# Will this change to a Trainium2 kernel pass its check?

The kernel runs 4 model parts in a row (aimv2, gmlpb, mamba370, rnnt) on the 8 cores of one Trainium2 chip. It is written with Tile and Bass and kept as a source tree under src/, which a build step joins into one file. The check builds it, runs it in the instruction-level simulator with the race detector on, and compares the outputs with a reference. The source before the change passes.

## The change

~~~diff
--- a/src/aimv2/attention.py
+++ b/src/aimv2/attention.py
@@ -105,7 +105,7 @@
         columns = vectors.turn(k, k.bank[1:3])
         lane, c = turned[2]
         lane.hold(nc.tensor, c)
-        warm(k, k.bank[3], 7)
+        warm(k, k.bank[3], 5)
         finished(k, "goff", *added[2:])
         finished(k, ["wsum", "wdiag", "prow"], (k.pe, counts[3]))
         finished(k, "wposT", *turned[2:])
--- a/src/aimv2/dense.py
+++ b/src/aimv2/dense.py
@@ -8,7 +8,7 @@
 from src.gmlpb.loads import constants
 from src.gmlpb.position import Turn, pad
 from src.mamba370 import weights
-ISSUE = {1: "down01", 2: "win1", 4: "win2", 5: "win0"}
+ISSUE = {1: "down01", 2: "win1", 4: "win2", 5: "down11"}
 def dense(k):
     nc = k.nc
     with section(k, "aimv2_dense"):
@@ -47,37 +47,33 @@
         k.act(nc.scalar.activation(k["hf"][:], k["spread"][:, vectors.A_LOG], ACT.Exp))
         copied[0].hold(nc.tensor, copied[1])
         k.dve.hold(nc.tensor, ready[-2])
-        pieces = [(k.bank[0], slice(0, 384)), (k.bank[4], slice(384, 512))]
+        pieces = [(k.bank[6], slice(0, 384)), (k.bank[4], slice(384, 512))]
         counts = [first_sums(k, 0, bank, cols=cols, late=(gate_up.GROUPS[-1][0], ready[-1])) for bank, cols in pieces]
-        sums = gate_up.later(k, 0, (k.bank[1], k.bank[2]))
-        ready = dense_in.norm_in(k, [(lambda i=i, p=p: first_out(k, 0, *p, counts[i]), p[1]) for i, p in enumerate(pieces)], k.bank[4])
-        k.stream.issue("down10")
-        nc.scalar.preload_act_table_set(GELU)
-        left = gate_up.later_out(k, 0, (k.bank[1], k.bank[2]), sums)
         k.io[0].hold(nc.tensor, rows)
         k.io[0].hold(nc.vector, rows)
-        done = dense_in.second_half(k, ready, [k.bank[b] for b in (0, 4, 1)], left)
+        seconds = [k.bank[b] for b in (5, 7, 0)]
+        dense_in.open_second(k, seconds)
+        ready = dense_in.norm_in(k, [(lambda i=i, p=p: first_out(k, 0, *p, counts[i]), p[1]) for i, p in enumerate(pieces)], k.bank[4])
+        nc.scalar.preload_act_table_set(GELU)
+        done = dense_in.second_half(k, ready, seconds)
         nc.scalar.preload_act_table_set(LN_EXP)
         c = dense_in.norm_second(k, done)
         ready = dense_in.rstd_second(k, c)
         send = dense_in.scale_second(k, ready)
         finished(k, "gvn", (k.dve, send))
         nc.scalar.preload_act_table_set(GELU)
-        banks = [k.bank[b] for b in (3, 6, 7)]
-        k.act.hold(nc.tensor, done[0])
+        banks = [k.bank[b] for b in (3, 1, 2)]
         counts = dense_in.first_half(k, banks)
-        k.pe.hold(nc.sync, counts[-1])
-        k.stream.issue("down11")
-        k.act.hold(nc.tensor, done[2])
-        turn.tiles(k.bank[0:2], 2)
-        sums = gate_up.later(k, 1, (k.bank[2], k.bank[4]))
-        dense_in.gelu_first(k, counts, banks)
-        gelued = k.act.n
+        k.act.hold(nc.tensor, done[1])
+        turn.tiles(seconds[0:2], 2)
+        sums = gate_up.later(k, 0, (k.bank[6], k.bank[4]))
+        gelued = list(dense_in.gelu_first(k, counts, banks))
         for _ in range(2):
             turned = turn.copy(nc.vector, k.dve)
-        end = gate_up.later_out(k, 1, (k.bank[2], k.bank[4]), sums)
+        end = gate_up.later_out(k, 0, (k.bank[6], k.bank[4]), sums)
         finished(k, "wposT", turned)
-        finished(k, ["bank0", "bank1"], turned)
-        finished(k, "bank2", (k.dve, end))
-        finished(k, "bank3", (k.act, gelued))
+        for b, c in zip((0, 3, 1, 2), [done[2], *gelued]):
+            finished(k, f"bank{b}", (k.act, c))
+        finished(k, ["bank4", "bank6"], (k.dve, end))
+        finished(k, ["bank5", "bank7"], turned)
 
--- a/src/aimv2/gate_up.py
+++ b/src/aimv2/gate_up.py
@@ -1,10 +1,10 @@
 from src.common.dims import ABC, ACT, ALU, D, OWN
 from src.common.lanes import Ring
 AHEAD = [(0, 3), (3, 3)]
-WHOLE = [(6, 2)]
-PART = [(8, 5), (13, 5), (18, 4)]
+WHOLE = [(6, 2), (8, 2), (10, 2)]
+PART = [(12, 5), (17, 5)]
 GROUPS = AHEAD + WHOLE + PART
-LATER = [(8, 4), (12, 5), (17, 5)]
+LATER = PART
 FIRST, LAST, ALL = (0, ABC), (ABC, D), (0, OWN)
 def _weight(k, which, f):
     if f < 20:
@@ -57,8 +57,8 @@
     sg_read = {}
     for g, (f0, cnt) in enumerate(GROUPS):
         pair = banks.take(nc.tensor)
-        tokens, width = (FIRST, OWN) if g < 2 else (ALL, OWN) if g < 3 else (FIRST, ABC)
-        read = _sums(k, pair, (f0, cnt), tokens, width, g < 3)
+        tokens, width = (FIRST, OWN) if g < 2 else (ALL, OWN) if g < 5 else (FIRST, ABC)
+        read = _sums(k, pair, (f0, cnt), tokens, width, g < 5)
         sg = k[f"sg{g % 2}"][:].rearrange("p i t -> p (i t)")[:, 0:width * cnt].rearrange("p (i t) -> p i t", t=width)
         view = [p[:, 0:width * cnt].rearrange("p (i t) -> p i t", t=width) for p in pair]
         k.pe.hold(nc.scalar, read[0])
--- a/src/aimv2/project.py
+++ b/src/aimv2/project.py
@@ -39,8 +39,9 @@
         view, c = flip(k, bank, k["h2_1"][:], 128, 4)
         k.pe.hold(nc.vector, c)
         gain = column(k, "aimv2_g_m", 8)
-        for t in range(8):
-            last = nc.vector.tensor_scalar(k["h2T"][:, t, ABC:ABC + D], view[:, t % 4, D * (t // 4):D * (t // 4) + D], gain[:, t:t + 1], None, ALU.mult)
+        for n in range(2):
+            tiles = slice(4 * n, 4 * n + 4)
+            last = nc.vector.tensor_tensor(k["h2T"][:, tiles, ABC:ABC + D], view[:, :, D * n:D * n + D], gain[:, tiles].unsqueeze(2).to_broadcast([128, 4, D]), ALU.mult)
         return k.dve, k.dve(last)
     def root(self):
         k, nc, dve, st = self.k, self.k.nc, self.k.dve, self.k["stats2"]
@@ -58,9 +59,11 @@
             k.dve.hold(nc.tensor, self.scaled[n])
             view, c = flip(k, banks[n], k["h2_0"][:, 512 * n:512 * n + 512], ABC, 4)
             k.pe.hold(engine, c)
-            for t in range(4):
-                to, g = k["h2T"][:, 4 * n + t, 0:ABC], gain[:, 4 * n + t:4 * n + t + 1]
-                last = engine.activation(to, view[:, t], ACT.Copy, scale=g) if engine is nc.scalar else engine.tensor_scalar(to, view[:, t], g, None, ALU.mult)
+            if engine is nc.vector:
+                last = engine.tensor_tensor(k["h2T"][:, 4:8, 0:ABC], view, gain[:, 4:8].unsqueeze(2).to_broadcast([128, 4, ABC]), ALU.mult)
+            else:
+                for t in range(4):
+                    last = engine.activation(k["h2T"][:, t, 0:ABC], view[:, t], ACT.Copy, scale=gain[:, t:t + 1])
             out.append((lane, lane(last)))
         return out
 
--- a/src/gmlpb/dense_in.py
+++ b/src/gmlpb/dense_in.py
@@ -19,20 +19,20 @@
     dve.hold(nc.tensor, c)
     view, c = flip(k, bank, xn[:], ABC, 4)
     return flip_out(k, k["ghT"][:], view, c, column(k, "gmlpb_g_a0", 8))
-def second_half(k, ready, banks, free):
+def open_second(k, banks):
+    for j in range(3):
+        k.nc.tensor.matmul(banks[j][0:ABC, :], k["ones"][32:33, 0:ABC], k["brow"][32:33, 512 * j:512 * j + 512], start=True, stop=False)
+def second_half(k, ready, banks):
     nc, pe, act = k.nc, k.pe, k.act
     done = []
     for j in range(3):
         ps = banks[j]
         (name, c0, n), = _weight(k, HALF + 512 * j, 512)
         k.stream.ready(nc.tensor, name)
-        if j == 2:
-            k.dve.hold(nc.tensor, free)
         for kt in range(4):
             k.dve.hold(nc.tensor, ready - 3 + kt)
-            nc.tensor.matmul(ps[0:ABC, :], k["ghT"][:, kt, :], k[name][:, kt, c0:c0 + n], start=kt == 0, stop=False)
-        c = pe(nc.tensor.matmul(ps[0:ABC, :], k["ones"][32:33, 0:ABC], k["brow"][32:33, 512 * j:512 * j + 512], start=False, stop=True))
-        pe.hold(nc.scalar, c)
+            last = nc.tensor.matmul(ps[0:ABC, :], k["ghT"][:, kt, :], k[name][:, kt, c0:c0 + n], start=False, stop=kt == 3)
+        pe.hold(nc.scalar, pe(last))
         done.append(act(nc.scalar.activation(k["gv"][:, 512 * j:512 * j + 512], ps[0:ABC, :], ACT.Gelu_apprx_tanh)))
     return done
 def norm_second(k, done):
@@ -65,5 +65,5 @@
         k.pe.hold(k.nc.scalar, counts[g])
         for i in range(cnt):
             last = k.nc.scalar.activation(k["uT"][:, u0 + i, :], banks[g][:, ABC * i:ABC * i + ABC], ACT.Gelu_apprx_tanh, bias=k["ucols"][:, u0 + i:u0 + i + 1])
-        k.act(last)
+        yield k.act(last)
 
--- a/src/gmlpb/dense_out.py
+++ b/src/gmlpb/dense_out.py
@@ -1,9 +1,10 @@
 from src.aimv2 import gate_up
-from src.aimv2.down import first_out, release, rest_out, rest_sums
+from src.aimv2.down import first_out, release
 from src.common.dims import ABC, ALU, LN_EXP
-from src.common.pe import Feed, warm
+from src.common.pe import warm
 from src.common.section import behind, finished, section
 from src.mamba370.own import norm_in, turned
+from src.rnnt import drive, loop
 def dense_out(k):
     nc, pe, dve = k.nc, k.pe, k.dve
     with section(k, "gmlpb_out"):
@@ -26,14 +27,14 @@
             for t in range(4 * g, 4 * g + 4):
                 mm = nc.tensor.matmul(k.bank[5][0:ABC, :], prod[:, t, :], k[f"wout{t // 6}"][:, t % 6, :], start=False, stop=t == 11)
         c = pe(mm)
-        multiplied = gate_up.later_mul(k, 2, k.bank[0:2])
+        multiplied = gate_up.later_mul(k, 1, (k.bank[0], k.bank[3]))
         finished(k, "hid", (dve, multiplied))
         for h in range(2):
             k.stream.release(f"wout{h}", pe, c)
         pe.hold(nc.vector, c)
         added = dve(nc.vector.tensor_tensor(y[:], k.bank[5][0:ABC, :], k["y0_0"][:, 0:512], ALU.add))
         finished(k, "y1", (dve, added))
-        k.first.take(8)
+        k.first.take(9)
         sent = norm_in(k, added, k.bank[6])
         finished(k, "send4", (dve, sent))
         dve.hold(nc.tensor, multiplied)
@@ -41,15 +42,13 @@
         finished(k, "y1T", (k.act, copied))
         k.first.drain()
         summed = pe.n
-        rest = Feed(rest_sums(k, k.bank[0], 0, 8))
-        rest.drain()
         first_out(k, 1, k.bank[7], count=summed)
-        summed = pe.n
+        state = loop.first(k, k.bank[3])
+        drive.bias_columns(k)
         release(k, 0)
         last = warm(k, k.bank[4], 1, 64)
         k.pool(nc.gpsimd.memset(k["pre"][:, :, 0:4], 0.0))
-        rest_out(k, k.bank[0], summed, "x1_1")
-        finished(k, ["bank0", "bank1", "bank5", "bank6", "bank7"], (pe, summed), (dve, dve.n), (k.act, copied))
+        finished(k, ["bank0", "bank1", "bank3", "bank5", "bank6", "bank7"], (pe, summed), (dve, dve.n), (k.act, copied))
         finished(k, "bank4", (pe, last))
         behind(k)
 
--- a/src/gmlpb/spatial.py
+++ b/src/gmlpb/spatial.py
@@ -5,6 +5,7 @@
 from src.common.section import behind, finished, section
 from src.gmlpb.config import parts
 from src.mamba370.weights import tap_diagonals
+BANKS = (0, 3, 1, 2)
 def spatial(k):
     nc, pe = k.nc, k.pe
     with section(k, "gmlpb_spatial"):
@@ -12,7 +13,7 @@
         copied, started = [], False
         for q in range(2):
             for th in range(2):
-                ps = k.bank[2 * q + th]
+                ps = k.bank[BANKS[2 * q + th]]
                 for c in range(8):
                     for rows, cols in parts(q):
                         mm = nc.tensor.matmul(ps[rows, 0:384], recv[:, c, cols], wposT[:, c, 384 * th:384 * th + 384], start=c == 0, stop=c == 7)
@@ -25,15 +26,16 @@
                 copied.append((k.dve, k.dve(nc.vector.scalar_tensor_tensor(k[f"send3_{q}"][:, 4 * th:4 * th + 4, :], out, k["ucols"][:, 12 + q:13 + q], off, ALU.mult, ALU.add))))
         for q in range(2):
             finished(k, f"send3_{q}", copied[2 * q + 1])
-        for b in range(2, 4):
-            finished(k, f"bank{b}", copied[b])
+        for i in range(2, 4):
+            finished(k, f"bank{BANKS[i]}", copied[i])
         behind(k)
         k.dve.hold(nc.vector)
         tap_diagonals(k)
         k.dve.hold(nc.tensor, copied[1][1])
-        sums = gate_up.later(k, 2, k.bank[0:2])
-        gate_up.later_tanh(k, 2, k.bank[0], sums[0])
+        pair = (k.bank[0], k.bank[3])
+        sums = gate_up.later(k, 1, pair)
+        gate_up.later_tanh(k, 1, pair[0], sums[0])
         k.first = Feed(first_pieces(k, 1, k.bank[7]))
-        k.first.take(4)
+        k.first.take(3)
         finished(k, "bank7", (pe, sums[1]))
 
--- a/src/mamba370/partial.py
+++ b/src/mamba370/partial.py
@@ -14,13 +14,12 @@
         for f in range(2):
             last = g.tensor_scalar(k["mwos"][:, f], k["mwos"][:, f], column(k, "own_g_o", 2)[:, f:f + 1], None, ALU.mult)
         self.s.mark("wo", k.pool, last)
-    def product(self, t):
+    def product(self, t, f):
         k, s, nc = self.k, self.s, self.k.nc
         number, reader = BANKS[t]
         s.need(nc.tensor, "wo", reader)
-        for f in range(2):
-            s.need(nc.tensor, f"F{f}")
-            last = nc.tensor.matmul(k.bank[number][:], k["mwos"][:, f, 128 * t:128 * t + 128], k[f"send5_{f}"][:].rearrange("p c l -> p (c l)"), start=f == 0, stop=f == 1)
+        s.need(nc.tensor, f"F{f}")
+        last = nc.tensor.matmul(k.bank[number][:], k["mwos"][:, f, 128 * t:128 * t + 128], k[f"send5_{f}"][:].rearrange("p c l -> p (c l)"), start=f == 0, stop=f == 1)
         s.mark(f"Y{t}", k.pe, last)
     def out(self, t, engine, lane):
         k, s = self.k, self.s
--- a/src/mamba370/sequence.py
+++ b/src/mamba370/sequence.py
@@ -1,6 +1,5 @@
 from src.common.dims import LN_EXP
 from src.common.lanes import Steps
-from src.common.pe import warm
 from src.common.section import behind, finished, section
 from src.mamba370 import link, steps
 from src.mamba370.mix import Mix
@@ -87,12 +86,12 @@
         mix.finish(0)
         nc.scalar.preload_act_table_set(LN_EXP)
         mix.join(3)
-        s.need(nc.tensor, "behind")
-        warm(k, bank[0], 4)
+        for t in range(4):
+            part.product(t, 0)
         mix.product(3)
         mix.finish(1)
         for t in range(4):
-            part.product(t)
+            part.product(t, 1)
             part.out(t, *(act if t % 2 else dve))
         for b, name in ((1, "Uz1"), (4, "F1"), (5, "X2"), (6, "X3")):
             finished(k, f"bank{b}", s.at[name])
--- a/src/rnnt/drive.py
+++ b/src/rnnt/drive.py
@@ -4,8 +4,7 @@
 GATES = (("r", 0, 4), ("n", 2, 5), ("z", 1, 6))
 def sums(k, bank):
     return k.bank[bank][:, 0:4 * A].rearrange("p (t a) -> p t a", t=4)
-def biases(k, ready):
-    k.dve.hold(k.nc.tensor, ready)
+def biases(k):
     for _, gate, bank in GATES:
         mm(k, sums(k, bank), k["ident"][:], k["rbias"][:, 4 * gate:4 * gate + 4].unsqueeze(2).to_broadcast([128, 4, A]), True)
 def bias_columns(k):
--- a/src/rnnt/last.py
+++ b/src/rnnt/last.py
@@ -5,14 +5,12 @@
 from src.mamba370 import own
 from src.rnnt import drive, loop, mlp
 LOADS = {0: "rup0", 2: "rup1", 4: "rdn0", 6: "rdn1"}
+REST = (2, 1, 1, 1, 1, 1, 1, 2, 0, 1)
 def last(k):
     nc = k.nc
     with section(k, "last"):
-        nc.scalar.preload_act_table_set(LN_EXP)
-        drive.bias_columns(k)
-        state = loop.first(k, k.bank[5])
-        drive.biases(k, state)
-        first_n = loop.early(k, state)
+        drive.biases(k)
+        first_n = loop.early(k)
         padded = k.pool(nc.gpsimd.memset(k["trC"][:], 0.0))
         gained = own.gained(k)
         product = Feed(own.w_out(k, gained, k.bank[2]))
@@ -23,7 +21,7 @@
         ready = own.add(k, scale, k.bank[2], k.pe.n, "y2T0")
         driven = drive.drive(k, ready)
         k.pool.hold(nc.vector, padded)
-        at, rest = {}, Feed(rest_sums(k, k.bank[0], 8, 22))
+        at, rest = {}, Feed(rest_sums(k, k.bank[0], 0, 22))
         def between(i):
             if i in LOADS:
                 k.pe.hold(nc.sync)
@@ -32,11 +30,10 @@
                 at["rows"] = own.rows(k, at.get("second", ready), k.bank[2], f"y2T{i // 4}")
             if i in (1, 2):
                 at["sums"] = own.add_up(k, i - 1, k.bank[3])
-            if i:
-                rest.take(1)
-            if i == 7:
+            rest.take(REST[i])
+            if i == 9:
                 at["rest"] = k.pe.n
-                release(k, 1, 2)
+                release(k, 0, 1, 2)
             if i == 8:
                 mlp.early(k, k.dve.n)
             if i == 9:
@@ -46,7 +43,7 @@
                 own.rows_out(k, at["rows"], k.bank[2], i // 4)
             if i == 2:
                 at["second"] = own.add(k, scale, k.bank[3], at["sums"], "y2T1")
-            if i == 7:
+            if i == 9:
                 rest_out(k, k.bank[0], at["rest"], "y0_1")
         end = loop.loop(k, driven, first_n, between, after)
         nc.scalar.preload_act_table_set(LN_EXP)
--- a/src/rnnt/loop.py
+++ b/src/rnnt/loop.py
@@ -21,8 +21,7 @@
     k.pe.hold(nc.vector, c)
     dve(nc.vector.tensor_copy(k["h0T"][:], view))
     return dve(nc.vector.tensor_copy(k["state0"][:], view))
-def early(k, ready):
-    k.dve.hold(k.nc.tensor, ready)
+def early(k):
     k.stream.ready(k.nc.tensor, "rback0", "rback1")
     return {bank: _back(k, bank, gate, k["h0T"], 0) for bank, gate in BACK}[N]
 def loop(k, driven, first_n, between, after):
--- a/src/rnnt/plan.py
+++ b/src/rnnt/plan.py
@@ -3,9 +3,9 @@
 from src.common.dims import BF16, F32, SEQ
 from src.rnnt.config import DIM
 PLAN = {
-    "rbias": (W + 44160, [128, 12], BF16),
-    "h0T": (W + 44192, [128, 4, SEQ], BF16),
-    **{n: (W + 44256 + 96 * i, [128, 4, SEQ], F32) for i, n in enumerate(("state0", "state1", "rg", "zg", "ng", "rn", "rn2", "gap", "part"))},
+    "rbias": (W + 46464, [128, 12], BF16),
+    "h0T": (W + 46496, [128, 4, SEQ], BF16),
+    **{n: (W + 46560 + 96 * i, [128, 4, SEQ], F32) for i, n in enumerate(("state0", "state1", "rg", "zg", "ng", "rn", "rn2", "gap", "part"))},
     "trC": (W + 53536, [128, 4, 64], BF16),
     "bmd": (CONST + 1664, [128, DIM], BF16),
     "x3": (W + 54048, [128, 4, 64], F32),
~~~

## Review

The change moves PSUM banks, weight groups, stream issues and the rnnt plan offsets. Which files does src/ hold?

~~~text
$ wc -l src/*
     1 src/NAME
    78 src/aimv2/attend.py
   118 src/aimv2/attention.py
     8 src/aimv2/config.py
    82 src/aimv2/dense.py
    40 src/aimv2/down.py
    73 src/aimv2/gate_up.py
    28 src/aimv2/loads.py
    44 src/aimv2/norm.py
    46 src/aimv2/plan.py
    65 src/aimv2/project.py
    43 src/aimv2/qkv.py
    40 src/aimv2/scores.py
   206 src/build.py
    19 src/common/arena.py
    40 src/common/consts.py
    10 src/common/dims.py
    22 src/common/exchange.py
    36 src/common/kit.py
    42 src/common/lanes.py
    15 src/common/norms.py
    38 src/common/outputs.py
    40 src/common/pe.py
    31 src/common/section.py
    44 src/common/stream.py
    67 src/common/vectors.py
     7 src/gmlpb/config.py
    68 src/gmlpb/dense_in.py
    54 src/gmlpb/dense_out.py
    30 src/gmlpb/loads.py
    29 src/gmlpb/offset.py
    26 src/gmlpb/plan.py
    30 src/gmlpb/position.py
    38 src/gmlpb/spatial.py
    26 src/main.py
     4 src/mamba370/config.py
    33 src/mamba370/link.py
    14 src/mamba370/loads.py
    52 src/mamba370/mix.py
    70 src/mamba370/own.py
    29 src/mamba370/partial.py
    52 src/mamba370/plan.py
    48 src/mamba370/project.py
   109 src/mamba370/sequence.py
    56 src/mamba370/steps.py
    26 src/mamba370/weights.py
     3 src/rnnt/config.py
    26 src/rnnt/drive.py
    55 src/rnnt/last.py
    12 src/rnnt/loads.py
    61 src/rnnt/loop.py
   100 src/rnnt/mlp.py
    22 src/rnnt/plan.py
    44 src/schedule.py
  2400 total
~~~

src/ holds 54 listed files of 2400 lines in total, with dense.py at 82 lines as the centre of the change. What does the old order of src/aimv2/dense.py look like, and which waits guard each bank there?

~~~text
$ cat -n src/aimv2/dense.py | sed -n '1,80p'
1	from src.aimv2 import gate_up
2	from src.aimv2.down import first_out, first_sums
3	from src.aimv2.project import Own
4	from src.common import vectors
5	from src.common.dims import ACT, GELU, LN_EXP, SILU
6	from src.common.section import finished, section
7	from src.gmlpb import dense_in
8	from src.gmlpb.loads import constants
9	from src.gmlpb.position import Turn, pad
10	from src.mamba370 import weights
11	ISSUE = {1: "down01", 2: "win1", 4: "win2", 5: "win0"}
12	def dense(k):
13	    nc = k.nc
14	    with section(k, "aimv2_dense"):
15	        own, turn = Own(k), Turn(k)
16	        k.stream.issue("wout0")
17	        rows = constants(k, k.io[0])
18	        own.last_sums()
19	        own.sums(0)
20	        own.last_root()
21	        c = own.sums(1)
22	        k.pe.hold(nc.sync, c)
23	        k.stream.issue("wpg")
24	        ready = [own.last_turn(k.bank[6])]
25	        own.root()
26	        turn.tiles(k.bank[4:6], 0)
27	        for lane, c in ready:
28	            lane.hold(nc.tensor, c)
29	        gate_up.ahead(k, 0, (k.bank[0], k.bank[1]))
30	        ready += own.turn((k.bank[7], k.bank[6]))
31	        gate_up.ahead(k, 1, (k.bank[2], k.bank[3]))
32	        k.stream.take(nc.vector)
33	        nc.scalar.preload_act_table_set(SILU)
34	        for _ in range(2):
35	            copied = turn.copy(nc.scalar, k.act)
36	        def behind(g):
37	            if g == 0:
38	                pad(k, nc.vector, k.dve, "wposT")
39	            if g in ISSUE:
40	                k.stream.issue(ISSUE[g])
41	            if g == 1:
42	                weights.halves(k)
43	            if 2 <= g <= 4:
44	                weights.fold(k, g - 2)
45	        ready = gate_up.gate_up(k, ready, behind)
46	        nc.scalar.preload_act_table_set(LN_EXP)
47	        k.act(nc.scalar.activation(k["hf"][:], k["spread"][:, vectors.A_LOG], ACT.Exp))
48	        copied[0].hold(nc.tensor, copied[1])
49	        k.dve.hold(nc.tensor, ready[-2])
50	        pieces = [(k.bank[0], slice(0, 384)), (k.bank[4], slice(384, 512))]
51	        counts = [first_sums(k, 0, bank, cols=cols, late=(gate_up.GROUPS[-1][0], ready[-1])) for bank, cols in pieces]
52	        sums = gate_up.later(k, 0, (k.bank[1], k.bank[2]))
53	        ready = dense_in.norm_in(k, [(lambda i=i, p=p: first_out(k, 0, *p, counts[i]), p[1]) for i, p in enumerate(pieces)], k.bank[4])
54	        k.stream.issue("down10")
55	        nc.scalar.preload_act_table_set(GELU)
56	        left = gate_up.later_out(k, 0, (k.bank[1], k.bank[2]), sums)
57	        k.io[0].hold(nc.tensor, rows)
58	        k.io[0].hold(nc.vector, rows)
59	        done = dense_in.second_half(k, ready, [k.bank[b] for b in (0, 4, 1)], left)
60	        nc.scalar.preload_act_table_set(LN_EXP)
61	        c = dense_in.norm_second(k, done)
62	        ready = dense_in.rstd_second(k, c)
63	        send = dense_in.scale_second(k, ready)
64	        finished(k, "gvn", (k.dve, send))
65	        nc.scalar.preload_act_table_set(GELU)
66	        banks = [k.bank[b] for b in (3, 6, 7)]
67	        k.act.hold(nc.tensor, done[0])
68	        counts = dense_in.first_half(k, banks)
69	        k.pe.hold(nc.sync, counts[-1])
70	        k.stream.issue("down11")
71	        k.act.hold(nc.tensor, done[2])
72	        turn.tiles(k.bank[0:2], 2)
73	        sums = gate_up.later(k, 1, (k.bank[2], k.bank[4]))
74	        dense_in.gelu_first(k, counts, banks)
75	        gelued = k.act.n
76	        for _ in range(2):
77	            turned = turn.copy(nc.vector, k.dve)
78	        end = gate_up.later_out(k, 1, (k.bank[2], k.bank[4]), sums)
79	        finished(k, "wposT", turned)
80	        finished(k, ["bank0", "bank1"], turned)
~~~

The file list gives src/aimv2/gate_up.py 73 lines, and the change makes LATER equal PART there. How do later, later_tanh and later_mul index groups, and how do their weights and sg tiles wait?

~~~text
$ cat -n src/aimv2/gate_up.py | sed -n '1,73p'
1	from src.common.dims import ABC, ACT, ALU, D, OWN
2	from src.common.lanes import Ring
3	AHEAD = [(0, 3), (3, 3)]
4	WHOLE = [(6, 2)]
5	PART = [(8, 5), (13, 5), (18, 4)]
6	GROUPS = AHEAD + WHOLE + PART
7	LATER = [(8, 4), (12, 5), (17, 5)]
8	FIRST, LAST, ALL = (0, ABC), (ABC, D), (0, OWN)
9	def _weight(k, which, f):
10	    if f < 20:
11	        name = f"{('gate', 'up')[which]}{f // 4}"
12	        return name, k[name][:, :, 128 * (f % 4):128 * (f % 4) + 128]
13	    return "gu5", k["gu5"][:, which, :, 128 * (f - 20):128 * (f - 20) + 128]
14	def _sums(k, pair, tiles, tokens, width, free=True):
15	    (f0, cnt), (t0, n) = tiles, tokens
16	    for f in range(f0, f0 + cnt):
17	        counts = []
18	        for which in range(2):
19	            name, w = _weight(k, which, f)
20	            k.stream.ready(k.nc.tensor, name)
21	            at = width * (f - f0) + (t0 if width == OWN else 0)
22	            for kt in range(8):
23	                last = k.nc.tensor.matmul(pair[which][:, at:at + n], w[:, kt, :], k["h2T"][:, kt, t0:t0 + n], start=kt == 0, stop=kt == 7)
24	            if f == f0 + cnt - 1 or f % 4 == 3:
25	                counts.append(k.pe(last))
26	        if free and (f % 4 == 3 or f == 21):
27	            for m in ("gate", "up") if f < 20 else ():
28	                k.stream.release(f"{m}{f // 4}", k.pe, k.pe.n)
29	            if f == 21:
30	                k.stream.release("gu5", k.pe, k.pe.n)
31	    return counts
32	def ahead(k, g, pair):
33	    _sums(k, pair, AHEAD[g], LAST, OWN, False)
34	def later(k, g, pair):
35	    return _sums(k, pair, LATER[g], LAST, D)
36	def _tokens(g, bank):
37	    return bank[:, 0:D * LATER[g][1]].rearrange("p (i t) -> p i t", t=D)
38	def later_tanh(k, g, bank, count):
39	    k.pe.hold(k.nc.scalar, count)
40	    k.dve.hold(k.nc.scalar)
41	    return k.act(k.nc.scalar.activation(k["dth"][:, 0:LATER[g][1]], _tokens(g, bank), ACT.Tanh, scale=0.5))
42	def later_mul(k, g, pair, count=0):
43	    nc, (f0, cnt) = k.nc, LATER[g]
44	    part = k["dpart"][:, 0:cnt]
45	    k.dve(nc.vector.scalar_tensor_tensor(part, k["dth"][:, 0:cnt], 1.0, _tokens(g, pair[0]), ALU.add, ALU.mult))
46	    k.pe.hold(nc.vector, count)
47	    k.dve.hold(nc.vector)
48	    return k.dve(nc.vector.scalar_tensor_tensor(k["hid"][:, f0:f0 + cnt, ABC:OWN], part, 0.5, _tokens(g, pair[1]), ALU.mult, ALU.mult))
49	def later_out(k, g, pair, counts):
50	    k.act.hold(k.nc.vector, later_tanh(k, g, pair[0], counts[0]))
51	    return later_mul(k, g, pair, counts[1])
52	def gate_up(k, ready, behind):
53	    nc, act, dve, hid = k.nc, k.act, k.dve, k["hid"]
54	    banks = Ring([(k.bank[2 * i], k.bank[2 * i + 1]) for i in range(2)])
55	    for lane, c in ready:
56	        lane.hold(nc.tensor, c)
57	    sg_read = {}
58	    for g, (f0, cnt) in enumerate(GROUPS):
59	        pair = banks.take(nc.tensor)
60	        tokens, width = (FIRST, OWN) if g < 2 else (ALL, OWN) if g < 3 else (FIRST, ABC)
61	        read = _sums(k, pair, (f0, cnt), tokens, width, g < 3)
62	        sg = k[f"sg{g % 2}"][:].rearrange("p i t -> p (i t)")[:, 0:width * cnt].rearrange("p (i t) -> p i t", t=width)
63	        view = [p[:, 0:width * cnt].rearrange("p (i t) -> p i t", t=width) for p in pair]
64	        k.pe.hold(nc.scalar, read[0])
65	        if g >= 2:
66	            dve.hold(nc.scalar, sg_read[g - 2])
67	        c = act(nc.scalar.activation(sg, view[0], ACT.Silu))
68	        act.hold(nc.vector, c)
69	        k.pe.hold(nc.vector, read[1])
70	        sg_read[g] = dve(nc.vector.tensor_tensor(hid[:, f0:f0 + cnt, 0:width], sg, view[1], ALU.mult))
71	        banks.give((act, c), (dve, sg_read[g]))
72	        behind(g)
73	    return [sg_read[g] for g in range(len(GROUPS))]
~~~

The file list gives src/common/stream.py 44 lines, and the change moves stream issues in dense.py. How do issue, ready and release wait and count?

~~~text
$ cat -n src/common/stream.py | sed -n '1,44p'
1	from src.common.arena import RING, SLOT, SLOTS
2	from src.common.lanes import Lane
3	from src.common.section import finished
4	class Stream:
5	    def __init__(self, k, loads, slots):
6	        self.k, self.loads, self.next = k, loads, 0
7	        self.lane = [Lane(k.tc, f"slot{s}") for s in range(SLOTS + 1)]
8	        self.slot = {load[0]: s for load, s in zip(loads, slots, strict=True)}
9	        self.holder, self.freed = {}, set()
10	        self.credit, self.arrival = {}, {}
11	        k.lanes += self.lane
12	        k.loose |= set(self.lane)
13	    def restart(self):
14	        self.credit, self.arrival = {}, {}
15	    def take(self, engine):
16	        name, shape, _ = self.loads[self.next]
17	        s = self.slot[name]
18	        old = self.holder.get(s)
19	        assert old is None or old in self.freed, f"{name} would overwrite {old}, which is still in use"
20	        for lane, count in self.credit.pop(s, ()):
21	            lane.hold(engine, count)
22	        self.holder[s] = name
23	        self.next += 1
24	        return self.k.place(name, RING + SLOT * s, shape)
25	    def issue(self, upto):
26	        k = self.k
27	        while upto not in self.holder.values() or self.holder[self.slot[upto]] != upto:
28	            name, _, parts = self.loads[self.next]
29	            t, lane = self.take(k.nc.sync), self.lane[self.slot[name]]
30	            for where, src in parts(k):
31	                lane.dma(k.nc.sync.dma_start(out=t[where], in_=src))
32	            self.arrival[name] = lane.n
33	            finished(k, name, (lane, lane.n))
34	    def ready(self, engine, *names):
35	        for name in names:
36	            if name in self.arrival:
37	                self.lane[self.slot[name]].hold(engine, self.arrival[name])
38	    def release(self, name, lane, count, last=True):
39	        s = self.slot[name]
40	        arrived = [(self.lane[s], self.arrival[name])] if name in self.arrival else []
41	        finished(self.k, name, *arrived, (lane, count))
42	        if last:
43	            self.credit[s] = ((lane, count),)
44	            self.freed.add(name)
~~~

The file list gives src/schedule.py 44 lines. Which order of sections and stream weights does this file fix?

~~~text
$ cat -n src/schedule.py | sed -n '1,44p'
1	from src.aimv2 import loads as aimv2_loads
2	from src.aimv2.attention import attention
3	from src.aimv2.dense import dense
4	from src.common import exchange, outputs
5	from src.common.dims import ABC
6	from src.gmlpb import loads as gmlpb_loads
7	from src.gmlpb.dense_out import dense_out
8	from src.gmlpb.spatial import spatial
9	from src.mamba370 import loads as mamba_loads
10	from src.mamba370.sequence import sequence
11	from src.rnnt.last import last
12	from src.rnnt import loads as rnnt_loads
13	LOADS = [*gmlpb_loads.POSITION, *aimv2_loads.FIRST, mamba_loads.W_IN[0], gmlpb_loads.W_OUT[0], *mamba_loads.W_IN[1:], *aimv2_loads.DOWN[0],
14	         *gmlpb_loads.W_IN, *aimv2_loads.DOWN[1][:2], gmlpb_loads.W_OUT[1], aimv2_loads.DOWN[1][2], mamba_loads.W_OUT[2], *mamba_loads.W_OUT[:2], *rnnt_loads.GATES[2:],
15	         *rnnt_loads.GATES[:2], *rnnt_loads.DENSE]
16	SLOT = [*range(14), 1,
17	        0, 14, 2, 3,
18	        4, 5, 6,
19	        7, 0, 2,
20	        8, 9,
21	        10, 11,
22	        0, 13, 12,
23	        2, 7, 1, 14,
24	        10, 3, 4, 8, 0]
25	def run(k):
26	    attention(k)
27	    turn = "R e S t -> S e R t"
28	    exchange.send(k, (k["recv1a"][:], k["send1a"][:], turn), (k["recv1b"][:], k["send1b"][:], turn))
29	    dense(k)
30	    exchange.send(k, (k["recv2"][0:ABC], k["gvn"][:].rearrange("p (s f) -> p s f", s=8), "R t S f -> S t R f"))
31	    spatial(k)
32	    exchange.send(k, *[(k[f"recv3_{q}"][:], k[f"send3_{q}"][:], "R f S t -> S f R t") for q in range(2)])
33	    dense_out(k)
34	    exchange.send(k, (k["recv4"][:], k["send4"][:], "R p q l -> S p R q l"))
35	    arrived = k.nc.gpsimd.tensor_copy(k["ghalf"][0:1, 0:1], k["recv4"][0:1, 0, 0, 0:1])
36	    early = outputs.gather_early(k, arrived)
37	    sequence(k)
38	    exchange.send(k, *[(k[f"recv5_{f}"][:], k[f"send5_{f}"][:], "R p S l -> S p R l") for f in range(2)])
39	    arrived = k.nc.gpsimd.tensor_copy(k["ghalf"][0:1, 1:2], k["recv5_1"][0:1, 0, 0:1])
40	    with k.tc.issue_after(arrived.ins):
41	        exchange.send(k, *[(k[f"recvb_{i}"][:], k[f"sendb_{i}"][:], "R p S q l -> S p R q l") for i in range(2)])
42	    outputs.store_early(k, *early)
43	    last(k)
44	    outputs.late(k, arrived)
~~~

stream.py lines 15 to 24 showed that a load waits on its slot's credit and asserts a release; schedule.py lines 13 to 24 pair loads and slots. Hazards to settle: stream slots overwritten or a deadlock from issuing down11 inside gate_up, banks 5 and 7 opened early, brow and ones read before arrival. Which names, shapes and splits do the loads have?

~~~text
$ grep -rnE . src/aimv2/loads.py
1:import concourse.bass as bass
2:from src.common.dims import A, AB, ABC, B, C, D
3:ALL = slice(None)
4:def _cols(name, lo, n, k0=0, k1=1024):
5:    return lambda k: [(ALL, k.ins[name][k0:k1, lo:lo + n].rearrange("(k p) n -> p k n", p=128))]
6:def _two(lo, n):
7:    return lambda k: [((ALL, i), k.ins[f"aimv2_w_{m}"][:, lo:lo + n].rearrange("(k p) n -> p k n", p=128)) for i, m in enumerate(("gate", "up"))]
8:def _down(n, j, cnt):
9:    return lambda k: [((ALL, slice(0, cnt)), k.ins["aimv2_w_down"][1024 * j:1024 * j + 128 * cnt, 512 * n:512 * n + 512].rearrange("(k p) n -> p k n", p=128))]
10:FIRST = [(f"wo{j}", [128, 4, 1024], _cols("aimv2_w_o", 0, 1024, 512 * j, 512 * j + 512)) for j in range(2)]
11:for _j in range(5):
12:    FIRST += [(f"{m}{_j}", [128, 8, 512], _cols(f"aimv2_w_{m}", 512 * _j, 512)) for m in ("gate", "up")]
13:FIRST += [("gu5", [128, 2, 8, 256], _two(2560, 256))]
14:DOWN = [[(f"down{n}{j}", [128, 8, 512], _down(n, j, cnt)) for j, cnt in enumerate((8, 8, 6))] for n in range(2)]
15:def x_tile(k, i):
16:    k.io[i].dma(k.nc.sync.dma_start(out=k[f"xt{i}"][:], in_=k.ins["aimv2_x"][128 * i:128 * i + 128, :]))
17:def gain(k, lane):
18:    lane.dma(k.nc.sync.dma_start(out=k["garows"][:], in_=k.ins["aimv2_g_a"].rearrange("(p k) -> p k", k=8)))
19:def qkv_weight(k, n, lane):
20:    lane.dma(k.nc.sync.dma_start(out=k["wqkv"][:, "qkv".index(n)], in_=k.ins[f"aimv2_w_{n}"].rearrange("(p k) n -> p k n", k=8)))
21:def own_rows(k, lane, pid):
22:    nc, x, abc, d = k.nc, k.ins["aimv2_x"], k["xo_0"], k["xo_1"]
23:    lane.dma(nc.gpsimd.dma_start(out=abc[0:A, :], in_=x[0:480, :].rearrange("(i r) f -> i r f", i=10)[:, bass.ds(pid * 6, 6), :]))
24:    for out, lo, hi, n in ((abc[A:AB, :], 480, 512, B), (abc[AB:ABC, :], 512, 768, C)):
25:        lane.dma(nc.gpsimd.dma_start(out=out, in_=x[lo:hi, :][bass.ds(pid * n, n), :]))
26:    for n in range(2):
27:        lane.dma(nc.gpsimd.dma_start(out=d[D * n:D * n + D, :], in_=x[768:1280, 512 * n:512 * n + 512][bass.ds(pid * D, D), :]))
28:    return lane.n
~~~

gate_up.py lines 26 to 30 showed that, when free is set, gate and up slots are released at f mod 4 equal to 3, and the gu5 slot at f 21. Which names have the loads of gmlpb, and where do its constants, such as brow, arrive?

~~~text
$ grep -rnE . src/gmlpb/loads.py
1:from src.common.dims import A, AB, ABC, rows_a
2:from src.gmlpb.config import DIM, HALF, OURS, T
3:ALL = slice(None)
4:def _w_in(j):
5:    return lambda k: [(ALL, k.ins["gmlpb_w_in0"][:, 1024 * j:1024 * j + 1024].rearrange("(k p) n -> p k n", p=128))]
6:def _w_pos(h):
7:    def parts(k):
8:        w = k.ins["gmlpb_w_pos0"]
9:        out = [((slice(0, A), c), rows_a(w, T)[4 * h + c]) for c in range(4)]
10:        for lo, n in ((A, 4), (AB, 32)):
11:            rows = w[480:512, :] if n == 4 else w[512:768, :]
12:            out.append((slice(lo, lo + n), rows.rearrange("(c r) s -> r c s", c=8)[:, 4 * h:4 * h + 4]))
13:        return out
14:    return parts
15:def _w_out(h):
16:    def parts(k):
17:        w = k.ins["gmlpb_w_out0"]
18:        whole, pairs = w.rearrange("(c f) n -> f c n", f=OURS)[0:128], w.rearrange("(j h f) n -> h f j n", h=2, f=OURS)[:, 128:192]
19:        if h == 0:
20:            return [(ALL, whole[:, 0:6])]
21:        return [((ALL, slice(0, 2)), whole[:, 6:8]), *[((slice(64 * i, 64 * i + 64), slice(2, 6)), pairs[i]) for i in range(2)]]
22:    return parts
23:POSITION = [(f"wp{h}", [ABC, 4, T], _w_pos(h)) for h in range(2)]
24:W_IN = [(f"win{j}", [128, 4, 1024], _w_in(j)) for j in (1, 2, 0)]
25:W_OUT = [(f"wout{h}", [128, 6, DIM], _w_out(h)) for h in range(2)]
26:def constants(k, lane):
27:    ins, row, start = k.ins, k["brow"], k.nc.sync.dma_start
28:    lane.dma(start(out=row[32:33, :], in_=ins["gmlpb_b_in0"].unsqueeze(0)[:, HALF:2 * HALF]))
29:    lane.dma(start(out=row[96:97, 0:512], in_=ins["gmlpb_b_out0"].unsqueeze(0)))
30:    return lane.n
~~~

dense_out now leaves the rest sums of tiles 0 to 7 to the last section. How do first_sums, first_out, rest_sums and release in down.py use their counts and weights?

~~~text
$ grep -rnE . src/aimv2/down.py
1:from src.common.dims import ABC, ALU, D
2:from src.common.pe import Feed
3:from src.common.section import finished
4:TILES = 22
5:def first_pieces(k, n, bank, lo=0, hi=TILES, cols=slice(0, 512), late=(TILES, 0)):
6:    nc = k.nc
7:    for f in range(lo, hi):
8:        if f == late[0]:
9:            k.dve.hold(nc.tensor, late[1])
10:        k.stream.ready(nc.tensor, f"down{n}{f // 8}")
11:        last = nc.tensor.matmul(bank[0:ABC, cols], k["hid"][:, f, 0:ABC], k[f"down{n}{f // 8}"][:, f % 8, cols], start=f == lo, stop=f == hi - 1)
12:        if f == hi - 1:
13:            k.pe(last)
14:        yield
15:def first_sums(k, *args, **kwargs):
16:    Feed(first_pieces(k, *args, **kwargs)).drain()
17:    return k.pe.n
18:def first_out(k, n, bank, cols=slice(0, 512), count=None):
19:    k.pe.hold(k.nc.vector, count)
20:    place = slice(512 * n + cols.start, 512 * n + cols.stop)
21:    c = k.dve(k.nc.vector.tensor_tensor(k["y0_0"][:, place], bank[0:ABC, cols], k["x1_0"][:, place], ALU.add))
22:    finished(k, "y0_0", (k.dve, c))
23:    return c
24:def rest_sums(k, bank, lo, hi):
25:    nc = k.nc
26:    for f in range(lo, hi):
27:        for n in range(2):
28:            k.stream.ready(nc.tensor, f"down{n}{f // 8}")
29:            last = nc.tensor.matmul(bank[D * n:D * n + D, :], k["hid"][:, f, ABC:ABC + D], k[f"down{n}{f // 8}"][:, f % 8, :], start=f == lo, stop=f == hi - 1)
30:        if f == hi - 1:
31:            k.pe(last)
32:        if f % 2:
33:            yield
34:def release(k, *pieces):
35:    for j in pieces:
36:        for n in range(2):
37:            k.stream.release(f"down{n}{j}", k.pe, k.pe.n)
38:def rest_out(k, bank, count, name):
39:    k.pe.hold(k.nc.vector, count)
40:    finished(k, name, (k.dve, k.dve(k.nc.vector.tensor_tensor(k[name][:], bank[:], k["x1_1"][:], ALU.add))))
~~~

The rest sums in last.py now start at tile 0 while down00 and down10 are released in dense_out. In which order does last.py issue the rdn loads against the rest sums?

~~~text
$ cat -n src/rnnt/last.py | sed -n '8,55p'
8	def last(k):
9	    nc = k.nc
10	    with section(k, "last"):
11	        nc.scalar.preload_act_table_set(LN_EXP)
12	        drive.bias_columns(k)
13	        state = loop.first(k, k.bank[5])
14	        drive.biases(k, state)
15	        first_n = loop.early(k, state)
16	        padded = k.pool(nc.gpsimd.memset(k["trC"][:], 0.0))
17	        gained = own.gained(k)
18	        product = Feed(own.w_out(k, gained, k.bank[2]))
19	        product.take()
20	        scale = own.scale(k, gained, k.bank[3])
21	        product.drain()
22	        nc.scalar.preload_act_table_set(SIGMOID)
23	        ready = own.add(k, scale, k.bank[2], k.pe.n, "y2T0")
24	        driven = drive.drive(k, ready)
25	        k.pool.hold(nc.vector, padded)
26	        at, rest = {}, Feed(rest_sums(k, k.bank[0], 8, 22))
27	        def between(i):
28	            if i in LOADS:
29	                k.pe.hold(nc.sync)
30	                k.stream.issue(LOADS[i])
31	            if i in (0, 4):
32	                at["rows"] = own.rows(k, at.get("second", ready), k.bank[2], f"y2T{i // 4}")
33	            if i in (1, 2):
34	                at["sums"] = own.add_up(k, i - 1, k.bank[3])
35	            if i:
36	                rest.take(1)
37	            if i == 7:
38	                at["rest"] = k.pe.n
39	                release(k, 1, 2)
40	            if i == 8:
41	                mlp.early(k, k.dve.n)
42	            if i == 9:
43	                warm(k, k.bank[2], 2)
44	        def after(i):
45	            if i in (0, 4):
46	                own.rows_out(k, at["rows"], k.bank[2], i // 4)
47	            if i == 2:
48	                at["second"] = own.add(k, scale, k.bank[3], at["sums"], "y2T1")
49	            if i == 7:
50	                rest_out(k, k.bank[0], at["rest"], "y0_1")
51	        end = loop.loop(k, driven, first_n, between, after)
52	        nc.scalar.preload_act_table_set(LN_EXP)
53	        end = mlp.mlp(k, end)
54	        finished(k, "y3", (k.dve, end))
55	        behind(k)
~~~

The slots of the loads that last.py issues decide whether a refill can meet the reads of down00 and down10, and this needs the list in rnnt/loads.py. Which order and count do GATES and DENSE have?

~~~text
$ grep -rnE . src/rnnt/loads.py
1:ALL = slice(None)
2:def _gates(name, h):
3:    return lambda k: [((ALL, ALL, g), k.ins[name][256 * h:256 * h + 256, 512 * g:512 * g + 512].rearrange("(k p) n -> p k n", p=128)) for g in range(3)]
4:def _plain(name, lo, n, k0, k1):
5:    return lambda k: [((ALL, ALL, slice(c, c + 256)), k.ins[name][k0:k1, lo + c:lo + c + 256].rearrange("(k p) n -> p k n", p=128)) for c in range(0, n, 256)]
6:GATES = [(f"rin{h}", [128, 2, 3, 512], _gates("rnnt_w_in", h)) for h in range(2)]
7:GATES += [(f"rback{h}", [128, 2, 3, 512], _gates("rnnt_w_back", h)) for h in range(2)]
8:DENSE = [("rwo", [128, 4, 512], _plain("rnnt_w_o", 0, 512, 0, 512))]
9:DENSE += [(f"rup{h}", [128, 4, 1024], _plain("rnnt_w_mup", 1024 * h, 1024, 0, 512)) for h in range(2)]
10:DENSE += [(f"rdn{h}", [128, 8, 512], _plain("rnnt_w_mdown", 0, 512, 1024 * h, 1024 * h + 1024)) for h in range(2)]
11:def biases(k, lane):
12:    return lane.dma(k.nc.sync.dma_start(out=k["bmd"][64:65, :], in_=k.ins["rnnt_b_mdown"].unsqueeze(0)))
~~~

rnnt/loads.py lines 6 to 10 with schedule.py lines 13 to 24 put rup1 in slot 4, where down00 lies, and rdn0 in slot 8, where down10 lies; last.py issues rup1 at step 2 before the rest sums take tiles 6 and 7. The number of tiles taken before step 2 hangs on Feed.take. How does Feed in src/common/pe.py advance its generator?

~~~text
$ cat -n src/common/pe.py | sed -n '1,40p'
1	from src.common.dims import ALU, BF16
2	def mm(k, out, lhsT, rhs, start, stop=False):
3	    return k.nc.tensor.matmul(out, lhsT, rhs, start=start, stop=stop, skip_group_check=True)
4	def flip(k, bank, src, n, tiles, width=128):
5	    step = 1024 // tiles
6	    ps = bank[:].bitcast(BF16).rearrange("p (t n) -> p t n", n=step)
7	    for t in range(tiles):
8	        last = k.nc.tensor.transpose(ps[0:width, t, 0:n], src[:, width * t:width * t + width], k["ident"][0:n, 0:n])
9	    return ps[0:width, :, 0:n], k.pe(last)
10	def flip_out(k, out, view, count, cols=None):
11	    k.pe.hold(k.nc.vector, count)
12	    if cols is None:
13	        return k.dve(k.nc.vector.tensor_copy(out, view))
14	    tiles = view.shape[1]
15	    for t in range(tiles):
16	        c = k.dve(k.nc.vector.tensor_scalar(out[:, t, :], view[:, t, :], cols[:, t:t + 1], cols[:, tiles + t:tiles + t + 1], ALU.mult, ALU.add))
17	    return c
18	class Feed:
19	    def __init__(self, *pieces):
20	        self.queue = list(pieces)
21	    def add(self, *pieces):
22	        self.queue += pieces
23	    def take(self, n=1):
24	        for i in range(n):
25	            while self.queue:
26	                try:
27	                    next(self.queue[0])
28	                    break
29	                except StopIteration:
30	                    self.queue.pop(0)
31	            else:
32	                return i
33	        return n
34	    def drain(self):
35	        while self.take():
36	            pass
37	def warm(k, bank, n, columns=512):
38	    for _ in range(n):
39	        last = k.nc.tensor.matmul(bank[:, 0:columns], k["ones"][:], k["ones"][:, 0:1].to_broadcast([128, columns]), start=True, stop=True)
40	    return k.pe(last)
~~~

Feed.take in src/common/pe.py lines 23 to 33 runs one yield per count, so tiles 0 to 5 are done before step 2. The class data race is likely.

## Verdict

1. The change moves down tiles 0 to 7 of the rest sums from dense_out to last.py, but release(k, 0) stays in dense_out, so stream.py line 19 lets slots 4 and 8 be refilled.
2. schedule.py lines 13 to 24 with the load lists give down00 and rup1 slot 4, down10 and rdn0 slot 8. last.py issues rup1 at step 2.
3. REST gives 2, 1 and 1 yields at steps 0, 1, 2; a yield covers two tiles (down.py line 32). Tiles 0 to 5 precede step 2. Tiles 6 and 7 follow the issue in between(2).
4. The sync wait at last.py line 29 covers pe.n before those matmuls. Before the change, the last section began at tile 8 and did not read down00. Now nothing orders the DMA of rup1 with the reads of down00 tiles 6 and 7, which should fire as a data race. rdn0, issued at step 4, comes after its readers.
5. Closed: gate2 and up2 slots are released at f 11 by group 4, before down11 at group 5; banks 5 and 7 by copied and ready in gate_up; bank 0 by ready[-1] in first_sums; brow by io[0].

Forecast: data race.

## The check

~~~text
tile_stack_aimv2_gmlpb_mamba370_rnnt.py: 52 modules, 2240 lines
E   concourse.bass_interp.WorkerRaceCondition: Worker process crashed during simulation: 1 (exit code 1), 2 (exit code 1), 3 (exit code 1), 4 (exit code 1), 5 (exit code 1), 6 (exit code 1), 7 (exit code 1), 8 (exit code 1)
E   Worker 1 raised bass_rust.RaceCondition: Single-core race (core 0)
E   WRITE(timed_kernel/rup1_4300) without proper synchronization with prior op READ(timed_kernel/down00_1662) which is PE instruction #1819, but this WRITE is only synchronized with PE instructions through #1810. The current op is SDMA packets on HWDGE queue of SP (qSPDynamicHW) engines 0,1,2,3,4,5,6,7,8,9,10,11,12,13,14,15 (#85 on engine 0).
E   Prior Instruction I-4313 :  PE Matmult out=[dt.float32@bank0_set:[[512, 64], [1, 512]]] in=[dt.bfloat16@timed_kernel/down00_1662_set+3072:[[4096, 128], [1, 512]], dt.bfloat16@timed_kernel/hid_1549_set+1056:[[3520, 128], [1, 64]]] start_tensor_calc=False stop_tensor_calc=False tile_size=(128, 64) tile_position=(0, 0)  layer=timed_kernel
E   Current Instruction I-4301 :  SP DMACopy wait:S[slot4]>=32 out=[dt.bfloat16@timed_kernel/rup1_4300_set:[[4096, 128], [1024, 4], [1, 256]]] in=[dt.bfloat16@rnnt_w_mup_set+1024:[[2048, 128], [262144, 4], [1, 256]]] queue=qSPDynamicHW mode=Copy oob_is_err=True cce_op=AluOpType.bypass single_packet=False ant_dge_precooked=True  update:S[slot4]+=16 layer=timed_kernel
E   Prior READ AP: PhysicalAccessPattern(ap=[[4096, 128], [1, 512]], offset=3072, dtype=dt.bfloat16, dynamic_ap_info=None, memref='timed_kernel/down00_1662', memsetref='timed_kernel/down00_1662_set', shape_register=None, bass_ap=None)
E   Current WRITE AP: PhysicalAccessPattern(ap=[[4096, 128], [1024, 4], [1, 256]], offset=0, dtype=dt.bfloat16, dynamic_ap_info=None, memref='timed_kernel/rup1_4300', memsetref='timed_kernel/rup1_4300_set', shape_register=None, bass_ap=None)
E   Shadow view of prior READ:2477
E   Shadow view of current WRITE:2479
E   Prior Instruction Traceback:
E     File "test_sim_stack_aimv2_gmlpb_mamba370_rnnt.py", line 1161, in test_tile_stack_aimv2_gmlpb_mamba370_rnnt
E       _rtest()
E     File "test_sim_stack_aimv2_gmlpb_mamba370_rnnt.py", line 867, in test_tile_stack_aimv2_gmlpb_mamba370_rnnt
E       _ret = tile_stack_aimv2_gmlpb_mamba370_rnnt_kernel(tc, ins, outs)
E     File "src/main.py:26, in tile_stack_aimv2_gmlpb_mamba370_rnnt_kernel
E       schedule__run(k)
E     File "src/schedule.py:43, in schedule__run
E       rnnt_last__last(k)
E     File "src/rnnt/last.py:48, in rnnt_last__last
E       end = rnnt_loop__loop(k, driven, first_n, between, after)
E     File "src/rnnt/loop.py:56, in rnnt_loop__loop
E       between(i)
E     File "src/rnnt/last.py:33, in between
E       rest.take(rnnt_last__REST[i])
E     File "src/common/pe.py:27, in take
E       next(self.queue[0])
E     File "src/aimv2/down.py:29, in aimv2_down__rest_sums
E       last = nc.tensor.matmul(bank[common_dims__D * n:common_dims__D * n + common_dims__D, :], k["hid"][:, f, common_dims__ABC:common_dims__ABC + common_dims__D], k[f"down{n}{f // 8}"][:, f % 8, :], start=f == lo, stop=f == hi - 1)
E   Current Instruction Traceback:
E     File "test_sim_stack_aimv2_gmlpb_mamba370_rnnt.py", line 1161, in test_tile_stack_aimv2_gmlpb_mamba370_rnnt
E       _rtest()
E     File "test_sim_stack_aimv2_gmlpb_mamba370_rnnt.py", line 867, in test_tile_stack_aimv2_gmlpb_mamba370_rnnt
E       _ret = tile_stack_aimv2_gmlpb_mamba370_rnnt_kernel(tc, ins, outs)
E     File "src/main.py:26, in tile_stack_aimv2_gmlpb_mamba370_rnnt_kernel
E       schedule__run(k)
E     File "src/schedule.py:43, in schedule__run
E       rnnt_last__last(k)
E     File "src/rnnt/last.py:48, in rnnt_last__last
E       end = rnnt_loop__loop(k, driven, first_n, between, after)
E     File "src/rnnt/loop.py:56, in rnnt_loop__loop
...
E     File "src/common/stream.py:31, in issue
E       lane.dma(k.nc.sync.dma_start(out=t[where], in_=src))
E   caused by RuntimeError: in instruction I-4301: OpDebugInfo(OpDebugInfoData { op_name: None, tensorizer_id: None, filename: Some("tile_stack_aimv2_gmlpb_mamba370_rnnt.py"), lineno: Some(274), bass_funcname: Some("common_stream__Stream.issue"), kernel_name: Some("test_tile_stack_aimv2_gmlpb_mamba370_rnnt:timed_kernel"), 
E   (The other workers' errors are in this exception's `raised`, and on stderr.)
1 failed
~~~

## Finding the cause

The output named a race of the rup1 write with the down00 read, as forecast. Do the reads of down00 stay ordered before the transfer when step 1 takes the fourth pair and step 2 takes none?

The message names the DMA write of rup1_4300 against the PE read of down00_1662 at element offset 3072, which is tile 6 of 512 columns each. schedule.py puts down00 and rup1 both in slot 4. In src/rnnt/last.py, between(2) first holds sync on pe.n and issues rup1, and then takes the rest pair. The new REST = (2, 1, 1, ...) has by then taken the pairs 0-1, 2-3 and 4-5, so tiles 6 and 7 are read after the count on which the transfer waits: the detector reports synchronization up to PE instruction #1810, while the read is #1819. The change set it off by starting rest_sums at tile 0 in the last section and by this REST tuple.

~~~diff
--- a/src/rnnt/last.py
+++ b/src/rnnt/last.py
@@ -5,7 +5,7 @@
 from src.mamba370 import own
 from src.rnnt import drive, loop, mlp
 LOADS = {0: "rup0", 2: "rup1", 4: "rdn0", 6: "rdn1"}
-REST = (2, 1, 1, 1, 1, 1, 1, 2, 0, 1)
+REST = (2, 2, 0, 1, 1, 1, 1, 2, 0, 1)
 def last(k):
     nc = k.nc
     with section(k, "last"):
~~~

The check likely passes: tiles 0 to 7 are read by the end of step 1, the sums of step 2 then increment pe, and rup1 waits for that count. The total stays at 11 pairs, so the results stay complete. A further fault hidden behind the first one is less likely.

~~~text
tile_stack_aimv2_gmlpb_mamba370_rnnt.py: 52 modules, 2240 lines
Relative error of output 0 in the simulator: 3.594e-03
Relative error of output 1 in the simulator: 5.473e-03
Relative error of output 2 in the simulator: 7.301e-03
Relative error of output 3 in the simulator: 8.547e-03
1 passed
~~~

## Why

In src/schedule.py, down00 and rup1 share slot 4. The change starts rest_sums at tile 0 in src/rnnt/last.py, with REST = (2, 1, 1, ...). At step 2, between holds sync on pe.n and issues rup1, and only afterwards takes tiles 6 and 7, which read down00. The RaceCondition names this write against the PE read at offset 3072, tile 6: the read is PE instruction #1819, the write is synchronized through #1810. With REST = (2, 2, 0, ...), these tiles are taken at step 1, and the check passed; that tuple was the one edit between the two runs.

In these runs the refill of slot 4 with rup1 raced when reads of down00 came after the pe count that sync waited for, and held when none did.

Read before the verdict: src/aimv2/dense.py:1-80, src/aimv2/gate_up.py:1-73, src/common/stream.py:1-44, src/schedule.py:1-44, src/rnnt/last.py:8-55, src/common/pe.py:1-40.
